# Will this change to a Trainium2 kernel pass its check?

The kernel runs 3 model parts in a row (whispe, codegen350, persimmon) on the 8 cores of one Trainium2 chip. It is written with Tile and Bass and kept as a source tree under src/, which a build step joins into one file. The check builds it, runs it in the instruction-level simulator with the race detector on, and compares the outputs with a reference. The source before the change passes.

## The change

~~~diff
--- a/src/common/vectors.py
+++ b/src/common/vectors.py
@@ -1,8 +1,8 @@
 from src.common.kit import BF
 from src.common.stream import landed
 from src.whispe.config import load
-def quad_tables(K):
-    for a in range(4):
+def quad_tables(K, norm):
+    for a in (2 * norm, 2 * norm + 1):
         for j in range(4):
             K.dve.wait_ge(*landed(K, load(f"q{a}{j}")))
 def later_vectors(K):
--- a/src/schedule.py
+++ b/src/schedule.py
@@ -60,7 +60,6 @@
     attention.maxima_row(K, A, 0, 0)
     attention.score_half(K, A, 1, 1, 0)
     vectors.later_vectors(K)
-    vectors.quad_tables(K)
     K.pe.wait_ge(K.sem.aug, 12)
 def stats(K, b):
     for i in (2 * b, 2 * b + 1):
@@ -96,6 +95,7 @@
         oproj.deal_mix(K, b)
 def whispe_ffn(K):
     quadnorm.combine(K, 0)
+    vectors.quad_tables(K, 0)
     oproj.finish(K, 0)
     oproj.turn(K, 1)
     quadnorm.turn(K, 0, 0)
@@ -132,6 +132,7 @@
         ffn1.up(K, 2, m)
         if m == 1:
             quadnorm.combine(K, 3)
+            vectors.quad_tables(K, 1)
             norm2.finish(K, 0)
             fuse.chunk(K, 3)
     quadnorm.turn(K, 3, 0)
@@ -275,6 +276,7 @@
     stream.stream(K, first.load("wo0"), loads1.loads(K))
     stream.stream(K, second.load("wq"), loads2.loads(K))
     stream.stream(K, third.load("wu0"), loads3.loads(K))
+    K.sp.wait_ge(K.sem.r_p[3][1], exchange.HERE)
     landed_rows(K, K.sp, (0, 1), K.sem.got0)
 def layers(K):
     S, m = K.sem, K.mem
--- a/src/whispe/config.py
+++ b/src/whispe/config.py
@@ -3,8 +3,8 @@
 BLOCKS, TILES, CHUNKS = 3, 6, 8
 HEADS = Attention(keys=768, causal=False, piece0={0: 0, 1: 6, 2: 12}, score_banks=(0, 2), mix_bank=6)
 LOADS = [
-    *"x0 x1 wq x2 x3 wk wv x4 x5 wo0 wo1 wo2 wo3".split(), *(f"q{a}{j}" for a in range(4) for j in range(4)),
-    *"xq0 xq1 xq2 xq3 wu0 wu1 wd0 wd1".split(),
+    *"x0 x1 wq x2 x3 wk wv x4 x5 wo0 wo1 wo2 wo3 xq0 xq1 xq2 xq3 wu0 wu1 wd0 wd1".split(),
+    *(f"q{a}{j}" for a in range(4) for j in range(4)),
 ]
 def load(name):
     return LOADS.index(name)
--- a/src/whispe/loads.py
+++ b/src/whispe/loads.py
@@ -14,9 +14,9 @@
     wo, wu, wd = w("w_o").rearrange("(s p) n -> p s n", s=8), by_chunk(w("w_up")), w("w_down").rearrange("(k p) n -> p k n", p=128)
     return [
         *[(m.wo1[:, s : s + 2], wo[:, s : s + 2]) for s in range(0, 8, 2)],
-        *[(m.tableq[rows_of(j), a], row(v, 256 * j, 256).broadcast_to([32, 256])) for a, v in enumerate(tables) for j in range(4)],
         *[(m.xq[rows_of(j)], mine[:, :, quarter(j)]) for j in range(4)],
         *[(chunked(m.wu1[:])[:, j : j + 2], wu[:, j : j + 2]) for j in (0, 2)],
         *[(m.wd1[:, k : k + 2], wd[:, k : k + 2]) for k in (0, 2)],
+        *[(m.tableq[rows_of(j), a], row(v, 256 * j, 256).broadcast_to([32, 256])) for a, v in enumerate(tables) for j in range(4)],
     ]
 
~~~

## Review

The diff moves the q-table loads to the end of LOADS and splits the wait in quad_tables. From the diff's tile name tableq and the call landed: where in src/ are tableq, landed and quad_tables defined, placed, read and called?

~~~text
$ grep -rnE 'tableq|landed|quad_tables|r_p\b' src
src/schedule.py:63:    vectors.quad_tables(K)
src/schedule.py:204:    K.pool.wait_ge(K.sem.r_p[3][1], exchange.HERE)
src/schedule.py:245:    landed_rows(K, K.pool, (2,), K.sem.got0b)
src/schedule.py:246:    landed_rows(K, K.pool, (3, 4), K.sem.got1)
src/schedule.py:255:                out3.landed_on(K, K.dve, n - 2)
src/schedule.py:260:def landed_rows(K, eng, folds, got):
src/schedule.py:269:    out3.landed_on(K, K.dve, 2)
src/schedule.py:270:    out3.landed_on(K, K.act, 3)
src/schedule.py:278:    landed_rows(K, K.sp, (0, 1), K.sem.got0)
src/common/arena.py:39:    ("tableq", [128, 4, 256], BF),
src/common/stream.py:12:def landed(K, k):
src/common/vectors.py:2:from src.common.stream import landed
src/common/vectors.py:4:def quad_tables(K):
src/common/vectors.py:7:            K.dve.wait_ge(*landed(K, load(f"q{a}{j}")))
src/common/fold.py:11:        K.pe.wait_ge(S.r_p[f][n], HERE)
src/common/sems.py:35:        self.r_p = [[getattr(self, f"r_p{f}{n}") for n in range(2)] for f in range(5)]
src/whispe/norm_in.py:2:from src.common.stream import landed
src/whispe/norm_in.py:7:    K.dve.wait_ge(*landed(K, load(f"x{i}")))
src/whispe/ffn.py:2:from src.common.stream import landed
src/whispe/ffn.py:9:            K.pe.wait_ge(*landed(K, load("wu0")))
src/whispe/ffn.py:10:            K.pe.wait_ge(*landed(K, load("wu1")))
src/whispe/ffn.py:24:        K.pe.wait_ge(*landed(K, load("wd0")))
src/whispe/ffn.py:32:            K.pe.wait_ge(*landed(K, load("wd1")))
src/whispe/ffn.py:38:    ffn.deal(K, b, n, mem.pe[:, b, :, half], mem.part[:, b % 2, :, half], S.r_p[b][n], (S.sent_p0, S.sent_p1)[b % 2])
src/whispe/loads.py:17:        *[(m.tableq[rows_of(j), a], row(v, 256 * j, 256).broadcast_to([32, 256])) for a, v in enumerate(tables) for j in range(4)],
src/whispe/qkv.py:2:from src.common.stream import landed
src/whispe/qkv.py:17:        K.pe.wait_ge(*landed(K, load(name)))
src/whispe/qkv.py:25:    K.pe.wait_ge(*landed(K, load("wv")))
src/whispe/oproj.py:5:from src.common.stream import landed
src/whispe/oproj.py:31:            K.dve.wait_ge(*landed(K, load(f"xq{j}")))
src/whispe/oproj.py:37:            K.pe.wait_ge(*landed(K, load(f"wo{s // 2}")))
src/whispe/oproj.py:47:    quadnorm.finish(K, b, m.z[:, b, :], m.tableq[:, 0, :], m.tableq[:, 1, :])
src/persimmon/fuse.py:2:from src.common.stream import landed
src/persimmon/fuse.py:8:    K.act.wait_ge(*landed(K, load(f"wu{8 + c}")))
src/persimmon/fuse.py:13:    K.dve.wait_ge(*landed(K, load(f"wu{c}")))
src/persimmon/ffn.py:4:from src.common.stream import landed
src/persimmon/ffn.py:32:                K.pe.wait_ge(*landed(K, load(f"wd{k}{half}")))
src/persimmon/ffn.py:42:                K.pe.wait_ge(*landed(K, load(f"wd{k}{half}")))
src/persimmon/out.py:3:from src.common.stream import landed
src/persimmon/out.py:12:        K.pe.wait_ge(*landed(K, load("bd")))
(48 lines in all)
~~~

The grep placed tableq at arena.py:39, landed at stream.py:12 and the printed reader of slots 0 and 1 at oproj.py:47; quad_tables is defined in vectors.py:4. Following landed from the diff: how does a load's index become a semaphore and count, and which queue slots does a load wait for?

~~~text
$ cat -n src/common/stream.py | sed -n '1,50p'
1	from src.common.sems import RING
2	def stream(K, first, loads, depth=RING):
3	    ring = K.sem.ring
4	    for k, (dst, src, *gates) in enumerate(loads, first):
5	        for gate in gates:
6	            K.sp.wait_ge(*gate)
7	        if k >= RING:
8	            K.sp.wait_ge(ring[k % RING], 16 * (k // RING))
9	        if k >= depth and depth < RING:
10	            K.sp.wait_ge(ring[(k - depth) % RING], 16 * ((k - depth) // RING + 1))
11	        K.sp.dma_start(out=dst, in_=src).then_inc(ring[k % RING], 16)
12	def landed(K, k):
13	    return K.sem.ring[k % RING], 16 * (k // RING + 1)
14	def by_chunk(ap):
15	    return ap.rearrange("(j p u) n -> p j u n", j=4, u=2)
16	def chunked(t):
17	    return t.rearrange("p (j u) n -> p j u n", u=2)
~~~

A load's index k gives ring[k % RING] and count 16 * (k // RING + 1), and the same index drives the SP wait before reuse. Hazards: index drift from list order, DVE reading tableq before its wait, and SP blocking at r_p. Following the schedule.py hunks: which calls stand around the quad_tables wait for slots 0 and 1 and its reader?

~~~text
$ cat -n src/schedule.py | sed -n '36,115p'
36	    norm_in.gain(K, 0)
37	    for i in (2, 3):
38	        norm_in.normalize(K, i)
39	        norm_in.turn(K, i)
40	    stats(K, 2)
41	    qkv.project(K, 0)
42	    norm_in.gain(K, 1)
43	    keep(K, 0)
44	    for i in (4, 5):
45	        norm_in.normalize(K, i)
46	        norm_in.turn(K, i)
47	    qkv.project(K, 1)
48	    norm_in.gain(K, 2)
49	    keep(K, 1)
50	    qkv.project_qk(K, 2)
51	    qkv.first_scores(K, 0)
52	    qkv.project_v(K, 2)
53	    keep(K, 2)
54	    exchange.hello(K)
55	    tables.widen(K)
56	    K.pe.wait_ge(K.sem.hevv, 4)
57	    qkv.first_scores(K, 1)
58	    K.pe.wait_ge(K.sem.qe, 9)
59	    consts.warm(K, 12, 0)
60	    attention.maxima_row(K, A, 0, 0)
61	    attention.score_half(K, A, 1, 1, 0)
62	    vectors.later_vectors(K)
63	    vectors.quad_tables(K)
64	    K.pe.wait_ge(K.sem.aug, 12)
65	def stats(K, b):
66	    for i in (2 * b, 2 * b + 1):
67	        norm_in.stats(K, i)
68	def keep(K, b):
69	    for x in range(3):
70	        qkv.keep(K, b, x)
71	def whispe_rounds(K):
72	    A = first.HEADS
73	    ahead = {(0, 1): (1, 1), (0, 4): (2, 0), (1, 1): (2, 1)}
74	    for b in range(3):
75	        for k in range(6):
76	            attention.piece(K, A, b, b, k)
77	            if k >= 2:
78	                attention.values(K, A, b, b, k - 2)
79	            if (b, k) in ahead:
80	                r, T = ahead[b, k]
81	                attention.score_half(K, A, r, r, T)
82	            if (b, k) in ((0, 5), (1, 3)):
83	                if b == 0:
84	                    K.pe.wait_ge(K.sem.colv, 1)
85	                attention.maxima_row(K, A, b + 1, b + 1, bank=7)
86	            if (b, k) == (1, 5):
87	                tables.turn(K)
88	            if (b, k) == (2, 2):
89	                oproj.turn(K, 0)
90	            if (b, k) == (2, 3):
91	                oproj.project(K, 0)
92	        attention.values(K, A, b, b, 4)
93	        attention.values(K, A, b, b, 5)
94	        if b == 0:
95	            exchange.wait_hello(K)
96	        oproj.deal_mix(K, b)
97	def whispe_ffn(K):
98	    quadnorm.combine(K, 0)
99	    oproj.finish(K, 0)
100	    oproj.turn(K, 1)
101	    quadnorm.turn(K, 0, 0)
102	    oproj.project(K, 1)
103	    quadnorm.combine(K, 1)
104	    oproj.finish(K, 1)
105	    consts.warm(K, 34, 0)
106	    for m in range(4):
107	        ffn1.up(K, 0, m)
108	        if m == 1:
109	            quadnorm.turn(K, 1, 1)
110	            oproj.turn(K, 2)
111	        if m == 2:
112	            oproj.project(K, 2)
113	    ffn1.down_first(K, 0)
114	    quadnorm.combine(K, 2)
115	    oproj.finish(K, 2)
~~~

The third hunk of schedule.py holds the later quad_tables wait and the combine of norm 3. Continuing from the hunk at line 132: which norm calls stand around the wait for slots 2 and 3, and what follows it?

~~~text
$ cat -n src/schedule.py | sed -n '116,195p'
116	    pieces1(K, 0)
117	    deal1(K, 0)
118	    for m in range(4):
119	        ffn1.up(K, 1, m)
120	        if m == 0:
121	            quadnorm.turn(K, 2, 2)
122	        if m % 2:
123	            fuse.chunk(K, m // 2)
124	    ffn1.down_first(K, 1)
125	    fuse.chunk(K, 2)
126	    pieces1(K, 1)
127	    deal1(K, 1)
128	    out1.add(K, 0)
129	    norm2.read(K, 0)
130	    fuse.columns(K)
131	    for m in range(4):
132	        ffn1.up(K, 2, m)
133	        if m == 1:
134	            quadnorm.combine(K, 3)
135	            norm2.finish(K, 0)
136	            fuse.chunk(K, 3)
137	    quadnorm.turn(K, 3, 0)
138	    fuse.chunk(K, 4)
139	    ffn1.down_first(K, 2)
140	    out1.add(K, 1)
141	    norm2.read(K, 1)
142	    pieces1(K, 2)
143	    quadnorm.combine(K, 4)
144	    norm2.finish(K, 1)
145	def pieces1(K, b):
146	    for n, T in ffn1.PIECES:
147	        ffn1.down(K, b, n, T)
148	def deal1(K, b):
149	    for n in range(2):
150	        ffn1.deal(K, b, n)
151	def codegen(K):
152	    A = second.HEADS
153	    qkv2.project(K, 0, range(2))
154	    quadnorm.turn(K, 4, 1)
155	    qkv2.project(K, 0, range(2, 3))
156	    qkv2.take(K, 0)
157	    qkv2.rotate(K, 0)
158	    qkv2.turn_values(K, 0)
159	    ffn2.up(K, 0, 0)
160	    ffn2.gelu(K, 0, 0)
161	    for c in (5, 6, 7):
162	        fuse.chunk(K, c)
163	    K.pool.wait_ge(*quadnorm.arrived(K, 4))
164	    deal1(K, 2)
165	    K.pe.wait_ge(K.sem.rq, 2)
166	    K.pe.wait_ge(K.sem.ve, 1)
167	    consts.warm(K, 16, 2)
168	    heads2(K, 1)
169	    out1.send(K, 0)
170	    out1.send(K, 1)
171	    ffn2.up(K, 1, 0)
172	    ffn2.gelu(K, 1, 0)
173	    K.pe.wait_ge(K.sem.rr, 4)
174	    K.pe.wait_ge(K.sem.ve, 2)
175	    attention.score_half(K, A, 3, 1, 0)
176	    ffn2.up(K, 1, 1)
177	    ffn2.gelu(K, 1, 1)
178	    K.act.preload_act_table_set("exp_and_others")
179	    attention.score_half(K, A, 3, 1, 1)
180	    ffn2.up(K, 0, 1, tiles=(0,))
181	    attention.maxima_row(K, A, 3, 1)
182	    ffn2.up(K, 0, 1, tiles=(1,))
183	    qkv2.wait_heads(K)
184	    attention.piece(K, A, 3, 1, 0)
185	    attention.piece(K, A, 3, 1, 1)
186	    K.pe.wait_ge(K.sem.ge, 18)
187	    K.pe.wait_ge(K.sem.hs, 5)
188	    attention.score_half(K, A, 4, 0, 0, banks=(0, 6))
189	    attention.piece(K, A, 3, 1, 2)
190	    attention.values(K, A, 3, 1, 0)
191	    attention.piece(K, A, 3, 1, 3)
192	    attention.values(K, A, 3, 1, 1)
193	    attention.score_half(K, A, 4, 0, 1, banks=(0, 6))
194	    attention.values(K, A, 3, 1, 2)
195	    attention.values(K, A, 3, 1, 3)
~~~

The slot 0 and 1 wait now stands between quadnorm.combine(K, 0) at line 98 and oproj.finish(K, 0) at line 99; the slot 2 and 3 wait stands before norm2.finish at line 135. Following the last schedule.py hunk: what surrounds the Pool wait on r_p[3][1] at line 204 and landed_rows?

~~~text
$ cat -n src/schedule.py | sed -n '196,275p'
196	    ffn2.mixed(K, 1)
197	    attention.maxima_row(K, A, 4, 0, bank=0)
198	    out1.add(K, 2)
199	    ffn2.down_first(K, 1)
200	    attention.piece(K, A, 4, 0, 0)
201	    attention.piece(K, A, 4, 0, 1)
202	    ffn2.turn_mix(K, 1)
203	    pieces2(K, 1)
204	    K.pool.wait_ge(K.sem.r_p[3][1], exchange.HERE)
205	    out1.send(K, 2)
206	    attention.values(K, A, 4, 0, 0)
207	    attention.values(K, A, 4, 0, 1)
208	    ffn2.mixed(K, 0)
209	    ffn2.gelu(K, 0, 1)
210	    ffn2.down_first(K, 0)
211	    ffn2.turn_mix(K, 0)
212	    out2.add(K, 1)
213	    norm3.read(K)
214	    for T in range(2):
215	        ffn2.down(K, 0, 0, T)
216	    quadnorm.combine(K, 5)
217	    norm3.finish(K)
218	    ffn2.down(K, 0, 1, 0)
219	    quadnorm.turn(K, 5, 2)
220	    ffn2.down(K, 0, 1, 1)
221	    for n in range(2):
222	        ffn2.deal(K, 0, n)
223	    out2.send(K, 1)
224	def heads2(K, b):
225	    qkv2.project(K, b)
226	    qkv2.take(K, b)
227	    qkv2.rotate(K, b)
228	    qkv2.turn_values(K, b)
229	def pieces2(K, b):
230	    for n in range(2):
231	        for T in range(2):
232	            ffn2.down(K, b, n, T)
233	        ffn2.deal(K, b, n)
234	def persimmon(K):
235	    fuse.bias_rows(K)
236	    fuse.bias_sum(K)
237	    for m in range(8):
238	        ffn3.up(K, m)
239	        if m % 2:
240	            ffn3.relu(K, m - 1)
241	            ffn3.relu(K, m)
242	        if m == 2:
243	            out2.add(K, 0)
244	            out2.send(K, 0)
245	    landed_rows(K, K.pool, (2,), K.sem.got0b)
246	    landed_rows(K, K.pool, (3, 4), K.sem.got1)
247	    for n in range(4):
248	        for T in range(2):
249	            ffn3.down_first(K, n, T)
250	            if n and T:
251	                out3.add(K, n - 1)
252	                if n < 3:
253	                    out3.send(K, n - 1)
254	            if n >= 2 and T:
255	                out3.landed_on(K, K.dve, n - 2)
256	            ffn3.down(K, n, T)
257	    out3.send(K, 2)
258	    out3.add(K, 3)
259	    out3.send(K, 3)
260	def landed_rows(K, eng, folds, got):
261	    for f in folds:
262	        eng.wait_ge(K.sem.r_y[f], SHARED)
263	    eng.nop().then_inc(got, 1)
264	def finish(K):
265	    S = K.sem
266	    K.pool.wait_ge(S.sent, 23 * SENT)
267	    K.pool.wait_ge(S.sent_p0, 6 * SENT)
268	    K.pool.wait_ge(S.sent_p1, 4 * SENT)
269	    out3.landed_on(K, K.dve, 2)
270	    out3.landed_on(K, K.act, 3)
271	    K.pool.nop().then_inc(S.fin, 1)
272	    K.act.nop().then_inc(S.fin, 1)
273	def weights(K):
274	    stream.stream(K, 0, loads1.first_loads(K))
275	    stream.stream(K, first.load("wo0"), loads1.loads(K))
~~~

The schedule reads and the diff showed where the waits sit, not which table slots each finish reads. Following quadnorm.finish at oproj.py:47 and norm2.finish at schedule.py line 135: which lines of src/ name the quadnorm calls and tableq?

~~~text
$ grep -rnE 'quadnorm|norm2|tableq|table_q|RING|LOADS|first\.load|second\.load|third\.load' src
src/schedule.py:4:from src.codegen350 import norm as norm2
src/schedule.py:8:from src.common import attention, consts, exchange, quadnorm, stream, vectors
src/schedule.py:98:    quadnorm.combine(K, 0)
src/schedule.py:101:    quadnorm.turn(K, 0, 0)
src/schedule.py:103:    quadnorm.combine(K, 1)
src/schedule.py:109:            quadnorm.turn(K, 1, 1)
src/schedule.py:114:    quadnorm.combine(K, 2)
src/schedule.py:121:            quadnorm.turn(K, 2, 2)
src/schedule.py:129:    norm2.read(K, 0)
src/schedule.py:134:            quadnorm.combine(K, 3)
src/schedule.py:135:            norm2.finish(K, 0)
src/schedule.py:137:    quadnorm.turn(K, 3, 0)
src/schedule.py:141:    norm2.read(K, 1)
src/schedule.py:143:    quadnorm.combine(K, 4)
src/schedule.py:144:    norm2.finish(K, 1)
src/schedule.py:154:    quadnorm.turn(K, 4, 1)
src/schedule.py:163:    K.pool.wait_ge(*quadnorm.arrived(K, 4))
src/schedule.py:216:    quadnorm.combine(K, 5)
src/schedule.py:219:    quadnorm.turn(K, 5, 2)
src/schedule.py:275:    stream.stream(K, first.load("wo0"), loads1.loads(K))
src/schedule.py:276:    stream.stream(K, second.load("wq"), loads2.loads(K))
src/schedule.py:277:    stream.stream(K, third.load("wu0"), loads3.loads(K))
src/common/arena.py:39:    ("tableq", [128, 4, 256], BF),
src/common/stream.py:1:from src.common.sems import RING
src/common/stream.py:2:def stream(K, first, loads, depth=RING):
src/common/stream.py:7:        if k >= RING:
src/common/stream.py:8:            K.sp.wait_ge(ring[k % RING], 16 * (k // RING))
src/common/stream.py:9:        if k >= depth and depth < RING:
src/common/stream.py:10:            K.sp.wait_ge(ring[(k - depth) % RING], 16 * ((k - depth) // RING + 1))
src/common/stream.py:11:        K.sp.dma_start(out=dst, in_=src).then_inc(ring[k % RING], 16)
src/common/stream.py:13:    return K.sem.ring[k % RING], 16 * (k // RING + 1)
src/common/sems.py:1:RING = 8
src/common/sems.py:27:        self.ring = [tc.alloc_semaphore(f"ring{i}") for i in range(RING)]
src/whispe/config.py:5:LOADS = [
src/whispe/config.py:10:    return LOADS.index(name)
src/whispe/ffn.py:1:from src.common import ffn, quadnorm
src/whispe/ffn.py:7:        K.pe.wait_ge(*quadnorm.arrived(K, b))
src/whispe/ffn.py:12:    ffn.up(K, 4 * b + m, m, K.mem.wu1, CHUNKS, lambda c: quadnorm.gathered(K, b, c))
src/whispe/loads.py:17:        *[(m.tableq[rows_of(j), a], row(v, 256 * j, 256).broadcast_to([32, 256])) for a, v in enumerate(tables) for j in range(4)],
src/whispe/oproj.py:1:from src.common import quadnorm
(65 lines in all)
~~~

Schedule line 204 shows a Pool wait on r_p[3][1], and lines 260-263 with the call at line 278 (from the first grep) show an SP tail that waits on r_y; oproj.py line 47 hands tableq slots 0 and 1 to quadnorm.finish. Following that call: which engines read the two table arguments, and what orders each reader after DVE's wait?

~~~text
$ cat -n src/common/quadnorm.py | sed -n '1,75p'
1	from src.common.exchange import HERE, gather
2	from src.common.kit import ALU, BF, EPS
3	DV0 = 12
4	def chain_bank(K, q):
5	    return K.mem.bank(7 if q in (0, 2) else 6)
6	def read(K, q, src):
7	    S, st, mv = K.sem, K.mem.stat[:, q, :], K.mem.mv[:, q, :]
8	    K.dve.bn_stats(out=st, in_=src).then_inc(S.dv, 1)
9	    K.dve.wait_ge(S.dv, DV0 + 4 * q + 1)
10	    K.dve.bn_aggr(out=mv, in_=st).then_inc(S.dv, 1)
11	    K.dve.wait_ge(S.dv, DV0 + 4 * q + 2)
12	    K.dve.scalar_tensor_tensor(out=mv[:, 1:2], in0=mv[:, 0:1], scalar=mv[:, 0:1], in1=mv[:, 1:2], op0=ALU.mult, op1=ALU.add).then_inc(S.cmb, 1)
13	def combine(K, q):
14	    S, m = K.sem, K.mem
15	    K.pe.wait_ge(S.cmb, q + 1)
16	    K.pe.matmul(chain_bank(K, q)[:, 256:258], lhsT=m.quad[:].rearrange("k j t -> k (j t)"), rhs=m.mv[:, q, :], start=True, stop=True).then_inc(S.cmo, 1)
17	def finish(K, q, src, gain=None, bias=None):
18	    S, m = K.sem, K.mem
19	    mom = chain_bank(K, q)[:, 256:258]
20	    cent, out, var, rstd = m.cent[:, q % 2, :], m.hq[:, q % 2, :], m.var[:, q : q + 1], m.rstd[:, q : q + 1]
21	    K.dve.wait_ge(S.cmo, q + 1)
22	    K.dve.tensor_scalar(out=var, in0=mom[:, 0:1], scalar1=mom[:, 0:1], scalar2=mom[:, 1:2], op0=ALU.mult, op1=ALU.subtract).then_inc(S.dv, 1)
23	    K.dve.wait_ge(S.dv, DV0 + 4 * q + 3)
24	    K.dve.tensor_scalar(out=var, in0=var, scalar1=-1.0, scalar2=EPS, op0=ALU.mult, op1=ALU.add).then_inc(S.vr, 1)
25	    K.pool.wait_ge(S.vr, q + 1)
26	    K.pool.tensor_tensor(out=rstd, in0=var, in1=m.half[:], op=ALU.pow).then_inc(S.pw, 1)
27	    if gain is not None:
28	        K.dve.scalar_tensor_tensor(out=cent, in0=src, scalar=mom[:, 0:1], in1=gain, op0=ALU.subtract, op1=ALU.mult).then_inc(S.dv, 1)
29	        K.dve.wait_ge(S.dv, DV0 + 4 * q + 4)
30	    K.dve.wait_ge(S.pw, q + 1)
31	    if q >= 2:
32	        K.dve.wait_ge(S.tq, q - 1)
33	    if gain is not None:
34	        K.dve.scalar_tensor_tensor(out=out, in0=cent, scalar=rstd, in1=bias, op0=ALU.mult, op1=ALU.add).then_inc(S.hq, 1)
35	    else:
36	        K.dve.tensor_scalar(out=out, in0=src, scalar1=mom[:, 0:1], scalar2=rstd, op0=ALU.subtract, op1=ALU.mult).then_inc(S.hq, 1)
37	def turn(K, q, slot):
38	    S, m = K.sem, K.mem
39	    out = chain_bank(K, q).bitcast(BF)[:, 640:896]
40	    K.pe.wait_ge(S.hq, q + 1)
41	    for u in range(2):
42	        t = K.pe.transpose(out[:, 128 * u : 128 * u + 128], m.hq[:, q % 2, u:256:2], m.ident[:])
43	    t.then_inc(S.tq, 1)
44	    K.act.wait_ge(S.tq, q + 1)
45	    K.act.copy(out=m.hT[:, q, :], in_=out).then_inc(S.hs, 1)
46	    K.pool.wait_ge(S.hs, q + 1)
47	    gather(K, m.every[:, slot], m.hT[:, q, :], S.r_h[q])
48	def gathered(K, slot, c):
49	    j, u = divmod(c, 2)
50	    at = 32 * (4 * u + j)
51	    return K.mem.every[:, slot, :, at : at + 32]
52	def arrived(K, q):
53	    return K.sem.r_h[q], HERE
~~~

In quadnorm.py lines 28 and 34 DVE reads gain and bias, behind the DVE wait in program order. Following norm2 (schedule.py line 4): which table slots does src/codegen350/norm.py use?

~~~text
$ grep -rnE 'tableq|def |eng|FIRST|len\(|LOADS|\*_|load\(|m\.[a-z0-9]+\[.*, \(|base' src/codegen350/norm.py
2:def read(K, b):
5:def finish(K, b):
7:    quadnorm.finish(K, 3 + b, m.y[:, b, :], m.tableq[:, 2, :], m.tableq[:, 3, :])
~~~

The same quadnorm lines place the reads on DVE; arena.py:39 lists tableq, the tile that the q loads write. Following that printed line: where do tableq, xq, wu1 and wd1 lie, and which tiles share those bytes?

~~~text
$ cat -n src/common/arena.py | sed -n '1,80p'
1	from math import prod
2	from concourse import mybir
3	from src.common.kit import BF, F32
4	BASE, TOP = 16512, 229344
5	def lay(at, *rows):
6	    plan = {}
7	    for name, shape, dtype in rows:
8	        plan[name] = (shape, dtype, at)
9	        at += (prod(shape[1:]) * (4 if dtype == F32 else 2) + 31) // 32 * 32
10	    return plan, at
11	A, END_A = lay(
12	    BASE,
13	    ("x", [128, 6, 1024], BF), ("h1", [128, 8, 768], BF),
14	    ("wq1", [128, 8, 128], BF), ("wk1", [128, 8, 128], BF), ("wv1", [128, 8, 128], BF),
15	    ("bv1", [1, 128], BF), ("bo1", [1, 1024], BF),
16	)
17	A2, _ = lay(BASE, ("tmp3", [128, 2, 1024], BF))
18	A3, END_A3 = lay(BASE, ("wd3", [128, 8, 2048], BF))
19	B, END_B = lay(END_A, ("wo1", [128, 8, 1024], BF), ("wu1", [128, 8, 512], BF), ("wd1", [128, 4, 1024], BF))
20	B2, END_B2 = lay(
21	    END_A,
22	    ("w3", [128, 8, 1024], BF),
23	    ("turn_q", [128, 2, 256], BF), ("turn_1", [128, 2, 256], F32), ("turn_2", [128, 2, 256], F32), ("turn_v", [128, 256], BF),
24	    ("relu3", [128, 4, 256], F32), ("bd3", [1, 2048], BF), ("brow", [128, 1024], BF),
25	)
26	C, END_C = lay(
27	    END_B,
28	    ("wq2", [128, 8, 128], BF), ("wk2", [128, 8, 128], BF), ("wv2", [128, 8, 128], BF),
29	    ("wo2", [128, 1024], BF), ("wu2", [128, 8, 512], BF), ("wd2", [128, 4, 1024], BF),
30	)
31	D, END_D = lay(END_C, ("wu3", [128, 16, 1024], BF))
32	E, END_E = lay(
33	    END_D,
34	    ("ident", [128, 128], BF), ("ones", [128, 128], BF), ("sel", [128, 2, 32], BF),
35	    ("quad", [128, 4, 32], F32), ("mask_qk", [128, 128], BF), ("mask_kq", [128, 128], BF),
36	    ("swap", [128, 128], BF), ("s16", [128, 16], F32), ("s32", [128, 32], F32), ("half", [128, 1], F32),
37	    ("veca", [9, 256], BF), ("vecb", [24, 256], BF), ("cola", [128, 4, 9], F32), ("colb", [128, 4, 24], F32),
38	    ("bd12", [33, 1024], BF),
39	    ("tableq", [128, 4, 256], BF),
40	    ("cos", [128, 512], BF), ("sin", [128, 512], BF), ("rcos", [128, 4, 16], BF), ("rsin", [128, 4, 16], BF),
41	    ("stat1", [128, 6, 2, 6], F32), ("mv1", [128, 6, 2], F32), ("rstd1", [128, 6], F32),
42	    ("qn", [128, 768], BF), ("kn", [128, 768], BF), ("qa", [128, 2, 768], BF), ("ka", [128, 2, 768], BF), ("v", [128, 6, 2, 65], BF),
43	    ("mcol", [128, 2, 4], BF), ("mpart", [128, 2, 2], BF), ("pT", [128, 4, 2, 256], BF), ("rsum", [128, 4], F32),
44	    ("mix", [128, 5, 2, 128], BF), ("mixT", [128, 2, 256], BF), ("mixg", [32, 3, 8, 128], BF), ("mixgT", [128, 2, 8, 32], BF), ("xq", [128, 3, 256], BF), ("z", [128, 3, 256], F32),
45	    ("stat", [128, 6, 6], F32), ("mv", [128, 6, 2], F32), ("var", [128, 6], F32), ("rstd", [128, 6], F32),
46	    ("cent", [128, 2, 256], F32), ("hq", [128, 2, 256], BF), ("hT", [128, 6, 256], BF),
47	    ("every", [128, 3, 8, 256], BF), ("hid", [128, 2, 4, 256], BF), ("part", [128, 2, 2, 1024], BF), ("pe", [128, 3, 2, 1024], BF),
48	    ("y", [128, 5, 256], BF), ("y3", [128, 4, 128], BF),
49	)
50	E1, _ = lay(E["mixg"][2], ("bcol", [128, 16, 32], BF), ("bup3", [128, 8], F32))
51	E0, _ = lay(E["pe"][2], ("wide", [128, 2, 4, 128], BF))
52	PRELUDE = ("s16", "s32", "veca")
53	assert A3["wd3"][2] + 6 * 4096 <= A["wq1"][2]
54	assert END_A3 <= END_A and END_B2 <= END_B and END_E <= TOP, (END_A3 - END_A, END_B2 - END_B, END_E - TOP)
55	class Arena:
56	    def __init__(self, nc, stack):
57	        stack.enter_context(nc.sbuf_tensor("arena", [128, TOP - BASE], mybir.dt.uint8))
58	        self.psum = stack.enter_context(nc.psum_tensor("banks", [128, 8 * 512], F32))
59	        self.placed = []
60	        for plan in (A, A2, A3, B, B2, C, D, E, E0, E1):
61	            for name, (shape, dtype, at) in plan.items():
62	                t = nc.alloc_sbuf_tensor_at(name, shape, dtype, offset=at)
63	                setattr(self, name, t)
64	                if name not in PRELUDE:
65	                    self.placed.append(t)
66	    def bank(self, i, n=1):
67	        return self.psum[:, 512 * i : 512 * (i + n)]
~~~

The arena.py lines put tableq in plan E at lines 32-49 with no overlay at its offset: E1 starts at mixg and E0 at pe, both later in the plan; norm.py line 7 gives slots 2 and 3 to quadnorm.finish on DVE. From the schedule hunk: to what is got0 mapped, and which config adds the length of LOADS?

~~~text
$ grep -rnE 'got0\b|r_y|HERE|SHARED|S\.fin|K\.sp\.|sem_clear|S\.ring|sem\.ring|load\(name\)|LOADS|len\(' src
src/schedule.py:9:from src.common.exchange import SENT, SHARED
src/schedule.py:204:    K.pool.wait_ge(K.sem.r_p[3][1], exchange.HERE)
src/schedule.py:262:        eng.wait_ge(K.sem.r_y[f], SHARED)
src/schedule.py:271:    K.pool.nop().then_inc(S.fin, 1)
src/schedule.py:272:    K.act.nop().then_inc(S.fin, 1)
src/schedule.py:278:    landed_rows(K, K.sp, (0, 1), K.sem.got0)
src/schedule.py:282:    done = {(S.got0, 1): [K.y0[:, :]], (S.got0b, 1): [K.y0b[:, :]], (S.got1, 1): [K.y1[:, :]], **{(S.got2[n], 1): [K.y2[n][:, :]] for n in range(4)}, (S.fin, 2): [*(t[:] for t in m.placed), m.psum[:]]}
src/schedule.py:291:    K.sp.dma_start(out=K.outs[0][0:512, :], in_=K.y0[:, :])
src/schedule.py:292:    K.sp.dma_start(out=K.outs[0][512:768, :], in_=K.y0b[:, :])
src/schedule.py:293:    K.sp.dma_start(out=K.outs[1][:, :], in_=K.y1[:, :])
src/schedule.py:295:        K.sp.dma_start(out=K.outs[2][:, 512 * n : 512 * n + 512], in_=K.y2[n][:, :])
src/common/stream.py:3:    ring = K.sem.ring
src/common/stream.py:6:            K.sp.wait_ge(*gate)
src/common/stream.py:8:            K.sp.wait_ge(ring[k % RING], 16 * (k // RING))
src/common/stream.py:10:            K.sp.wait_ge(ring[(k - depth) % RING], 16 * ((k - depth) // RING + 1))
src/common/stream.py:11:        K.sp.dma_start(out=dst, in_=src).then_inc(ring[k % RING], 16)
src/common/stream.py:13:    return K.sem.ring[k % RING], 16 * (k // RING + 1)
src/common/fold.py:1:from src.common.exchange import HERE, place_rows
src/common/fold.py:11:        K.pe.wait_ge(S.r_p[f][n], HERE)
src/common/fold.py:22:    place_rows(K, dst, K.mem.y[:, f, :], K.sem.r_y[f])
src/common/quadnorm.py:1:from src.common.exchange import HERE, gather
src/common/quadnorm.py:53:    return K.sem.r_h[q], HERE
src/common/ffn.py:23:            start=start and k == 0, stop=stop and k == len(terms) - 1,
src/common/exchange.py:2:HERE, SHARED, SENT = 16, 32, 16
src/common/exchange.py:6:    K.pool.wait_ge(K.sem.hello, HERE)
src/common/sems.py:14:    sent sent_p0 sent_p1 got0 got0b got1 got20 got21 got22 got23 fin
src/common/sems.py:22:    r_y0 r_y1 r_y2 r_y3 r_y4
src/common/sems.py:37:        self.r_y = [getattr(self, f"r_y{f}") for f in range(5)]
src/whispe/config.py:5:LOADS = [
src/whispe/config.py:9:def load(name):
src/whispe/config.py:10:    return LOADS.index(name)
src/whispe/loads.py:11:    pid = K.sp.partition_id()
src/whispe/qkv.py:17:        K.pe.wait_ge(*landed(K, load(name)))
src/whispe/oproj.py:3:from src.common.exchange import HERE, deal_tokens
src/whispe/oproj.py:21:    K.pe.wait_ge(S.r_mix[b], HERE)
src/persimmon/config.py:1:from src.codegen350.config import LOADS as SECOND
src/persimmon/config.py:2:from src.whispe.config import LOADS as FIRST
src/persimmon/config.py:7:LOADS = [*(f"wu{c}" for c in range(16)), *(f"wd{k}{n}" for k in range(8) for n in range(2)), "bd"]
src/persimmon/config.py:8:def load(name):
src/persimmon/config.py:9:    return len(FIRST) + len(SECOND) + LOADS.index(name)
(55 lines in all)
~~~

schedule.py line 282 maps got0 to y0, and line 264 onward shows finish; the SP tail follows the four stream calls of lines 274-277, and persimmon/config.py line 9 adds len(FIRST). The earlier list was cut at 40 lines, so from the diff's tile: which complete set of lines in src/ names tableq, the B-region tiles wu1 and wd1, or xq in plan E?

~~~text
$ grep -rnE '\btableq\b|\.wu1\b|\.wd1\b|\.xq\b|def load|len\(FIRST\)|r_p\[' src
src/schedule.py:204:    K.pool.wait_ge(K.sem.r_p[3][1], exchange.HERE)
src/common/arena.py:39:    ("tableq", [128, 4, 256], BF),
src/common/fold.py:11:        K.pe.wait_ge(S.r_p[f][n], HERE)
src/whispe/config.py:9:def load(name):
src/whispe/ffn.py:12:    ffn.up(K, 4 * b + m, m, K.mem.wu1, CHUNKS, lambda c: quadnorm.gathered(K, b, c))
src/whispe/ffn.py:19:    return [(K.mem.hid[:, b % 2, k, :], K.mem.wd1[:, k, :]) for k in range(4)]
src/whispe/ffn.py:38:    ffn.deal(K, b, n, mem.pe[:, b, :, half], mem.part[:, b % 2, :, half], S.r_p[b][n], (S.sent_p0, S.sent_p1)[b % 2])
src/whispe/loads.py:9:def loads(K):
src/whispe/loads.py:17:        *[(m.tableq[rows_of(j), a], row(v, 256 * j, 256).broadcast_to([32, 256])) for a, v in enumerate(tables) for j in range(4)],
src/whispe/loads.py:18:        *[(m.xq[rows_of(j)], mine[:, :, quarter(j)]) for j in range(4)],
src/whispe/loads.py:19:        *[(chunked(m.wu1[:])[:, j : j + 2], wu[:, j : j + 2]) for j in (0, 2)],
src/whispe/loads.py:20:        *[(m.wd1[:, k : k + 2], wd[:, k : k + 2]) for k in (0, 2)],
src/whispe/oproj.py:42:    K.dve.tensor_tensor(out=m.z[:, b, :], in0=out, in1=m.xq[:, b, :], op=ALU.add).then_inc(S.zc, 1)
src/whispe/oproj.py:47:    quadnorm.finish(K, b, m.z[:, b, :], m.tableq[:, 0, :], m.tableq[:, 1, :])
src/persimmon/config.py:8:def load(name):
src/persimmon/config.py:9:    return len(FIRST) + len(SECOND) + LOADS.index(name)
src/persimmon/loads.py:5:def loads(K):
src/build.py:158:def load(name):
src/codegen350/norm.py:7:    quadnorm.finish(K, 3 + b, m.y[:, b, :], m.tableq[:, 2, :], m.tableq[:, 3, :])
src/codegen350/config.py:10:def load(name):
src/codegen350/ffn.py:53:    ffn.deal(K, i, n, mem.pe[:, b, :, half], mem.part[:, b, :, half], S.r_p[i][n], (S.sent_p0, S.sent_p1)[b])
src/codegen350/loads.py:2:def loads(K):
~~~

The tableq list is complete: arena.py:39, one load line, oproj.py:47 for slots 0 and 1, codegen350/norm.py:7 for slots 2 and 3. Open is whether DVE or PE relied on the early q waits before reading xq and wo1. From oproj.py:31, 37, 42 and 47: do those readers carry their own load waits ahead of the reads?

~~~text
$ cat -n src/whispe/oproj.py | sed -n '17,50p'
17	    elif b == 1:
18	        K.pe.wait_ge(S.mix, 3)
19	    else:
20	        K.pe.wait_ge(S.hs, 1)
21	    K.pe.wait_ge(S.r_mix[b], HERE)
22	    for s in range(8):
23	        ins = K.pe.transpose(out[:, 32 * s : 32 * s + 32], m.mixg[:, b, s, :], m.ident[0:32, 0:32])
24	    ins.then_inc(S.mt, 1)
25	    K.dve.wait_ge(S.mt, b + 1)
26	    K.dve.tensor_copy(out=m.mixgT[:, b % 2], in_=out.rearrange("p (s t) -> p s t", s=8)).then_inc(S.mg, 1)
27	def project(K, b):
28	    S, m, out = K.sem, K.mem, quadnorm.chain_bank(K, b)[:, 0:256]
29	    if b == 0:
30	        for j in range(4):
31	            K.dve.wait_ge(*landed(K, load(f"xq{j}")))
32	    K.pe.wait_ge(S.mg, b + 1)
33	    for j in range(4):
34	        K.pe.matmul(out[rows_of(j)], lhsT=m.ones[0:1, 0:32], rhs=m.bo1[0:1, quarter(j)], start=True, stop=False)
35	    for s in range(8):
36	        if b == 0 and s % 2 == 0:
37	            K.pe.wait_ge(*landed(K, load(f"wo{s // 2}")))
38	        for j in range(4):
39	            ins = K.pe.matmul(out[rows_of(j)], lhsT=m.mixgT[:, b % 2, s, :], rhs=m.wo1[:, s, quarter(j)], start=False, stop=s == 7)
40	    ins.then_inc(S.zp, 1)
41	    K.dve.wait_ge(S.zp, b + 1)
42	    K.dve.tensor_tensor(out=m.z[:, b, :], in0=out, in1=m.xq[:, b, :], op=ALU.add).then_inc(S.zc, 1)
43	    K.dve.wait_ge(S.zc, b + 1)
44	    quadnorm.read(K, b, m.z[:, b, :])
45	def finish(K, b):
46	    m = K.mem
47	    quadnorm.finish(K, b, m.z[:, b, :], m.tableq[:, 0, :], m.tableq[:, 1, :])
~~~

oproj.py lines 29-31 and 36-37 show own load waits for xq on DVE and wo on PE, so neither reader rests on the moved q waits. The load lists of the second and third streams were not read. Does the changed kernel pass when the check runs?

## Verdict

1. The change moves the sixteen q loads behind xq, wu and wd, splits their DVE wait by norm, and adds an SP wait on r_p[3][1].
2. Index drift: LOADS and the list in whispe/loads.py change in the same order. landed and stream both derive the ring count from the index (stream.py lines 7-13), and SP waits for the load RING places earlier before it reuses a semaphore. The length of LOADS is unchanged, so persimmon/config.py line 9 keeps its base. Closed.
3. Table reads: before, one quad_tables call with sixteen DVE waits preceded the finish calls that read tableq. The complete grep gives slots 0 and 1 to oproj.py line 47 and slots 2 and 3 to codegen350/norm.py line 7. quadnorm.py lines 28 and 34 read them on DVE. The new waits name exactly those slots and stand at schedule.py ahead of oproj.finish(K, 0) and norm2.finish(K, 0). Closed.
4. Other readers: oproj.py lines 31 and 37 wait for xq and wo themselves. Closed.
5. Memory: arena.py puts tableq and xq in plan E, outside overlays E0 and E1: E0 starts at pe, behind both, and E1 starts at mixg, behind tableq, and ends inside mixg, ahead of xq; wu1 and wd1 share region B with B2. The gates of later loads into B2 were not read: open, but their order is unchanged.
6. The SP wait follows the four stream calls in weights and precedes SP's landed_rows; Pool already waits for the same count at line 204. A block there is unlikely.
The risk that weighs most is step 3, and it comes out safe.

Forecast: passes.

## The check

~~~text
tile_stack_whispe_codegen350_persimmon.py: 33 modules, 1401 lines
Relative error of output 0 in the simulator: 3.332e-03
Relative error of output 1 in the simulator: 4.742e-03
Relative error of output 2 in the simulator: 5.692e-03
1 passed
~~~

## What the pass rests on

The check passed with all three outputs compared, so the moved waits, the index order and the added SP wait hold. The lines read make the wait quad_tables(K, 0) the one that orders the DVE reads of tableq slots 0 and 1 after their loads. With that wait taken away, does the race detector report those reads?

quad_tables(K, 0) in whispe_ffn makes DVE wait for the eight loads that write tableq slots 0 and 1, just before quadnorm.finish reads them as gain and bias. The preceding waits on xq in oproj.py line 31 cover loads that now stand ahead of the q loads in LOADS, so they do not cover those writes. Without it nothing that was read orders the DMA writes before the DVE reads, and the race detector should name a race on tableq.

~~~diff
--- a/src/schedule.py
+++ b/src/schedule.py
@@ -95,7 +95,6 @@
         oproj.deal_mix(K, b)
 def whispe_ffn(K):
     quadnorm.combine(K, 0)
-    vectors.quad_tables(K, 0)
     oproj.finish(K, 0)
     oproj.turn(K, 1)
     quadnorm.turn(K, 0, 0)
~~~

Data race: the race detector likely stops the run with RaceCondition between a DMA write of tableq slot 0 or 1 and the DVE scalar_tensor_tensor in quadnorm.finish of the first norm.

~~~text
tile_stack_whispe_codegen350_persimmon.py: 33 modules, 1400 lines
E   concourse.bass_interp.WorkerRaceCondition: Worker process crashed during simulation: 1 (exit code 1), 2 (exit code 1), 3 (exit code 1), 4 (exit code 1), 5 (exit code 1), 6 (exit code 1), 7 (exit code 1), 8 (exit code 1)
E   Worker 1 raised bass_rust.RaceCondition: Single-core race (core 0)
E   READ(timed_kernel/tableq_136) without proper synchronization with prior op WRITE(timed_kernel/tableq_136) that updates ring5 to 48, but this READ only waited on ring5 >= 32. The prior op is SDMA packets on HWDGE queue of SP (qSPDynamicHW) engines 0,1,2,3,4,5,6,7,8,9,10,11,12,13,14,15 (#21 on engine 0).
E   Prior Instruction I-261 :  SP DMACopy wait:S[ring5]>=32 out=[dt.bfloat16@timed_kernel/tableq_136_set:[[1024, 32], [1, 256]]] in=[dt.bfloat16@whispe_g_m_set:[[0, 32], [1, 256]]] queue=qSPDynamicHW mode=Copy oob_is_err=True cce_op=AluOpType.bypass single_packet=False ant_dge_precooked=True  update:S[ring5]+=16 layer=timed_kernel
E   Current Instruction I-1214 : DVE TensorScalarPtr out=[dt.float32@timed_kernel/cent_163_set:[[512, 128], [1, 256]]] in=[dt.float32@timed_kernel/z_158_set:[[768, 128], [1, 256]], dt.float32@banks_set+3840:[[4096, 128], [1, 1]], dt.bfloat16@timed_kernel/tableq_136_set:[[1024, 128], [1, 256]]] op0=AluOpType.subtract reverse0=False op1=AluOpType.mult reverse1=False apply_transpose=False is_tensor_scalar_addr=False is_scalar_tensor_tensor=True is_tensor_tensor_scan=False negate_second_output=False  update:S[dv]++1 layer=timed_kernel
E   Prior WRITE AP: PhysicalAccessPattern(ap=[[1024, 32], [1, 256]], offset=0, dtype=dt.bfloat16, dynamic_ap_info=None, memref='timed_kernel/tableq_136', memsetref='timed_kernel/tableq_136_set', shape_register=None, bass_ap=None)
E   Current READ AP: PhysicalAccessPattern(ap=[[1024, 128], [1, 256]], offset=0, dtype=dt.bfloat16, dynamic_ap_info=None, memref='timed_kernel/tableq_136', memsetref='timed_kernel/tableq_136_set', shape_register=None, bass_ap=None)
E   Shadow view of prior WRITE:340
E   Shadow view of current READ:712
E   Prior Instruction Traceback:
E     File "test_sim_stack_whispe_codegen350_persimmon.py", line 1161, in test_tile_stack_whispe_codegen350_persimmon
E       _rtest()
E     File "test_sim_stack_whispe_codegen350_persimmon.py", line 867, in test_tile_stack_whispe_codegen350_persimmon
E       _ret = tile_stack_whispe_codegen350_persimmon_kernel(tc, ins, outs)
E     File "src/main.py:24, in tile_stack_whispe_codegen350_persimmon_kernel
E       schedule__layers(K)
E     File "src/schedule.py:285, in schedule__layers
E       schedule__weights(K)
E     File "src/schedule.py:275, in schedule__weights
E       common_stream__stream(K, whispe_config__load("wo0"), whispe_loads__loads(K))
E     File "src/common/stream.py:11, in common_stream__stream
E       K.sp.dma_start(out=dst, in_=src).then_inc(ring[k % common_sems__RING], 16)
E   Current Instruction Traceback:
E     File "test_sim_stack_whispe_codegen350_persimmon.py", line 1161, in test_tile_stack_whispe_codegen350_persimmon
E       _rtest()
E     File "test_sim_stack_whispe_codegen350_persimmon.py", line 867, in test_tile_stack_whispe_codegen350_persimmon
E       _ret = tile_stack_whispe_codegen350_persimmon_kernel(tc, ins, outs)
E     File "src/main.py:24, in tile_stack_whispe_codegen350_persimmon_kernel
E       schedule__layers(K)
E     File "src/schedule.py:288, in schedule__layers
E       schedule__whispe_ffn(K)
E     File "src/schedule.py:98, in schedule__whispe_ffn
E       whispe_oproj__finish(K, 0)
E     File "src/whispe/oproj.py:47, in whispe_oproj__finish
E       common_quadnorm__finish(K, b, m.z[:, b, :], m.tableq[:, 0, :], m.tableq[:, 1, :])
E     File "src/common/quadnorm.py:28, in common_quadnorm__finish
E       K.dve.scalar_tensor_tensor(out=cent, in0=src, scalar=mom[:, 0:1], in1=gain, op0=common_kit__ALU.subtract, op1=common_kit__ALU.mult).then_inc(S.dv, 1)
E   caused by RuntimeError: in instruction I-1214: OpDebugInfo(OpDebugInfoData { op_name: None, tensorizer_id: None, filename: Some("tile_stack_whispe_codegen350_persimmon.py"), lineno: Some(352), bass_funcname: Some("common_quadnorm__finish"), kernel_name: Some("test_tile_stack_whispe_codegen350_persimmon:timed_kernel"), 
E   (The other workers' errors are in this exception's `raised`, and on stderr.)
1 failed
~~~

## Why

In src/whispe/config.py and src/whispe/loads.py the q loads move behind xq, wu and wd in the same order, so landed in src/common/stream.py still yields the ring semaphore and count that each load raises. Load q00 now has index 21 and raises ring5 to 48; xq0, at index 13, raises it to 32. With quad_tables(K, 0) the kernel passed; without it, worker 1 raised RaceCondition, because the DVE read of tableq at src/common/quadnorm.py line 28 had waited on ring5 only to 32. The runs do not isolate quad_tables(K, 1) or the added SP wait on r_p[3][1].

In these runs, the first quadnorm's tableq read held where DVE had earlier waited for the q loads of slots 0 and 1, and failed where its ring5 wait stopped below q00's count.

Read before the verdict: src/common/stream.py:1-50, src/schedule.py:36-115, src/schedule.py:116-195, src/schedule.py:196-275, src/common/quadnorm.py:1-75, src/common/arena.py:1-80, src/whispe/oproj.py:17-50.
